# Will this change to a Trainium2 kernel pass its check?

The kernel runs 3 model parts in a row (glmedge, zamba, falcon3) on the 8 cores of one Trainium2 chip. It is written with Tile and Bass and kept as a source tree under src/, which a build step joins into one file. The check builds it, runs it in the instruction-level simulator with the race detector on, and compares the outputs with a reference. The source before the change passes.

## The change

~~~diff
--- a/src/common/partial.py
+++ b/src/common/partial.py
@@ -1,8 +1,8 @@
 from src.common import exchange, matmul
-def groups(k, n, b, banks, weights, features, sems):
+def groups(k, n, b, span, banks, weights, features, sems):
     pe, act, dve = sems
     message = k.t.m_part[:, n % 2]
-    for q in range(4):
+    for q in span:
         i = 4 * b + q
         ps, before = k.bank[banks[i % len(banks)]], i - len(banks)
         if before >= 0:
--- a/src/glmedge/down.py
+++ b/src/glmedge/down.py
@@ -1,18 +1,19 @@
 from src.common import exchange, norm, outputs, partial, stream, vectors
 from src.common.types import AF, OP
 from src.glmedge import plan
-def project(k, b):
+def project(k, b, span):
     t, s = k.t, k.s
-    if b == 0:
+    if (b, span[0]) == (0, 0):
         for i in range(3):
             k.pe.wait_ge(s.full[plan.WD[i]], plan.FULL_WD[i])
         k.pe.wait_ge(s.ffn_dve, 21)
     weights = lambda j: stream.view(k, plan.WD[j // 2], 2, 2048)[:, j % 2, :]
     features = [t.hid[:, j, b * 128:(b + 1) * 128] for j in range(6)]
-    partial.groups(k, b, b, (0, 1, 2, 3), weights, features, (s.down_pe, s.down_act, s.down_dve))
-    k.pool.wait_ge(s.down_act, 2 * b + 2)
-    k.pool.wait_ge(s.down_dve, 2 * b + 2)
-    exchange.send(k, exchange.PART, b, t.m_part[:, b % 2, :, 0:256], s.part_sent[b % 2])
+    partial.groups(k, b, b, span, (0, 1, 2, 3), weights, features, (s.down_pe, s.down_act, s.down_dve))
+    if span[-1] == 3:
+        k.pool.wait_ge(s.down_act, 2 * b + 2)
+        k.pool.wait_ge(s.down_dve, 2 * b + 2)
+        exchange.send(k, exchange.PART, b, t.m_part[:, b % 2, :, 0:256], s.part_sent[b % 2])
 def add(k, b):
     t, s, cols, ps = k.t, k.s, slice(b * 128, (b + 1) * 128), k.bank[6 + b % 2]
     k.pe.wait_ge(s.recv[exchange.PART][b], 16)
--- a/src/schedule.py
+++ b/src/schedule.py
@@ -9,6 +9,7 @@
 from src.zamba import loads as zloads
 from src.zamba import oproj as zoproj
 from src.zamba import prep as zprep
+FRONT, REAR = (0, 1), (2, 3)
 def start(k):
     vectors.gain(k)
     for b in range(3):
@@ -16,7 +17,7 @@
     vectors.angles(k)
     stream.emit(k, loads.first(k))
     vectors.load(k)
-    stream.emit(k, loads.rest(k) + zloads.loads(k) + floads.loads(k) + zloads.last(k) + floads.last(k))
+    stream.emit(k, loads.rest(k) + zloads.early(k) + zloads.gate(k) + floads.loads(k) + floads.last(k))
     k.act.preload_act_table_set(norm.TABLE)
     consts.emit(k)
     prep.gain(k)
@@ -75,32 +76,36 @@
         ffn.project(k, j)
         ffn.activate(k, j)
     zprep.emit(k)
-    for b in range(3):
-        down.project(k, b)
-        if b > 0:
-            down.add(k, b - 1)
-            if b > 1:
-                down.hand_over(k, 0)
+    down.project(k, 0, FRONT + REAR)
+    down.project(k, 1, FRONT + REAR)
+    down.add(k, 0)
+    down.project(k, 2, FRONT)
+    down.hand_over(k, 0)
+    down.project(k, 2, REAR)
+    down.add(k, 1)
 def zamba_front(k):
     project.statistics(k, 0)
-    project.project(k, 0)
+    project.project(k, 0, 0)
+    down.hand_over(k, 1)
+    project.project(k, 0, 1)
     dt.project(k, 0)
     down.add(k, 2)
     down.tell(k)
     project.spread(k, 0)
     project.scale(k, 0)
-    down.hand_over(k, 1)
-    down.store(k, 0)
     project.statistics(k, 1)
+    project.project(k, 1, 0)
     down.hand_over(k, 2)
-    project.project(k, 1)
+    for b in range(2):
+        down.store(k, b)
+    project.project(k, 1, 1)
     dt.project(k, 1)
     project.spread(k, 1)
     project.scale(k, 1)
-    down.store(k, 1)
     zprep.factors(k)
     project.statistics(k, 2)
-    project.project(k, 2)
+    project.project(k, 2, 0)
+    project.project(k, 2, 1)
     dt.project(k, 2)
     dt.softplus(k)
     project.spread(k, 2)
@@ -112,72 +117,74 @@
     dt.turn(k)
     for i in range(4, 6):
         conv.convolve(k, i)
-    project.gate(k, 0, 0)
-    project.gate(k, 0, 1)
     link.products(k)
-def zamba_back(k):
+    for part in range(2):
+        project.gate(k, 0, part)
     for r in range(3):
         link.values(k, r)
+def zamba_back(k):
+    turn = lambda *which: [keys.turn(k, i) for i in which]
     for g in range(2):
         scan.fade(k, 0, g, 0)
-        keys.turn(k, g)
     project.gate_silu(k, 0)
     project.gate(k, 1, 0)
     scan.mix(k, 0, 0)
     scan.mix(k, 0, 1)
     gate.emit(k, 0)
-    for b in range(3):
-        outputs.arrived(k, 0, b)
     scan.fade(k, 1, 0, 0)
     scan.fade(k, 1, 0, 1)
-    keys.turn(k, 2)
+    turn(0, 1)
+    zoproj.project(k, 0, FRONT)
+    gate.sums(k, 0)
+    zoproj.project(k, 0, REAR)
+    for b in range(3):
+        outputs.arrived(k, 0, b)
+    scan.fade(k, 1, 1, 0)
+    turn(2)
+    scan.fade(k, 1, 1, 1)
+    turn(3)
     project.gate(k, 1, 1)
-    scan.fade(k, 1, 1, 0)
-    keys.turn(k, 3)
-    gate.sums(k, 0)
-    zoproj.project(k, 0)
-    scan.fade(k, 1, 1, 1)
     project.gate_silu(k, 1)
-    project.gate(k, 2, 0)
     scan.mix(k, 1, 0)
     scan.mix(k, 1, 1)
     gate.emit(k, 1)
-    keys.turn(k, 4)
-    keys.turn(k, 5)
+    project.gate(k, 2, 0)
+    turn(4, 5)
+    zoproj.add(k, 0)
     for r in range(3):
         scan.fade(k, 2, 0, r)
-        keys.turn(k, 6 + r)
+        turn(6 + r)
+    tokens.emit(k)
+    zoproj.project(k, 1, FRONT)
+    gate.sums(k, 1)
+    zoproj.project(k, 1, REAR)
+    zoproj.store(k, 0)
+    turn(9, 10)
     project.gate(k, 2, 1)
-    gate.sums(k, 1)
-    zoproj.project(k, 1)
     project.gate_silu(k, 2)
-    for b in range(9, 13):
-        keys.turn(k, b)
-    zoproj.add(k, 0)
+    turn(11, 12)
     scan.mix(k, 2, 0)
-    for b in range(13, 16):
-        keys.turn(k, b)
-    tokens.emit(k)
-    zoproj.store(k, 0)
+    turn(13, 14, 15)
+    fqkv.statistics(k)
+    fqkv.project(k)
+    fqkv.rotate(k)
     for r in range(3):
         scan.fade(k, 2, 1, r)
     scan.mix(k, 2, 1)
     gate.emit(k, 2)
-    fqkv.statistics(k)
-    fqkv.project(k)
-    fqkv.rotate(k)
-    gate.sums(k, 2)
-    zoproj.project(k, 2)
     attend.scores(k)
     attend.softmax(k)
     zoproj.add(k, 1)
+    zoproj.project(k, 2, FRONT)
+    gate.sums(k, 2)
+    attend.turn(k)
+    zoproj.project(k, 2, REAR)
+    attend.mix(k)
+    foproj.project(k)
     zoproj.store(k, 1)
-    attend.turn(k)
-    attend.mix(k)
-    zoproj.add(k, 2)
-    foproj.project(k)
     for b in range(2):
         outputs.arrived(k, 1, b)
+    zoproj.add(k, 2)
     zoproj.store(k, 2)
     final.emit(k)
 def run(tc, ins, outs):
--- a/src/zamba/loads.py
+++ b/src/zamba/loads.py
@@ -1,22 +1,23 @@
 import concourse.bass as bass
 from src.common import exchange, stream
 from src.zamba import plan
-def loads(k):
+def _halves(k, slots, of, free):
+    out = []
+    for i, slot in enumerate(slots):
+        to = stream.view(k, slot, 8, 512)
+        out.append((slot, free[i], [(to[:, a:a + 4, :], of[:, 8 * i + a:8 * i + a + 4, :]) for a in (0, 4)]))
+    return out
+def early(k):
     s = k.s
     u, pair = k.ins["zamba_w_u"].rearrange("(k p) c -> p k c", p=128), k.pid // 2
     to = stream.view(k, plan.PG, 16, 128)
     out = [(plan.PG, (s.oproj_pe, 3), [(to[:, :, 64 * i:64 * i + 64], u[:, :, bass.ds(pair * 64 + c, 64)]) for i, c in enumerate((4096, 4352))])]
-    wide = ((plan.V, u[:, :, bass.ds(k.pid * 512, 512)], ((s.qkv_pe, 3), (s.ffn_pe, 3))),
-            (plan.Z, k.ins["zamba_w_z"].rearrange("(k p) c -> p k c", p=128), ((s.recv[exchange.X2][2], 16), None)))
-    for slots, of, free in wide:
-        for i, slot in enumerate(slots):
-            to = stream.view(k, slot, 8, 512)
-            out.append((slot, free[i], [(to[:, a:a + 4, :], of[:, 8 * i + a:8 * i + a + 4, :]) for a in (0, 4)]))
-    return out
-def last(k):
-    of, out = k.ins["zamba_w_o"].rearrange("(j p) c -> p j c", p=128), []
+    out += _halves(k, plan.V, u[:, :, bass.ds(k.pid * 512, 512)], ((s.qkv_pe, 3), (s.ffn_pe, 3)))
+    of = k.ins["zamba_w_o"].rearrange("(j p) c -> p j c", p=128)
     for i, slot in enumerate(plan.O):
         to = stream.view(k, slot, 2, 2048)
-        out.append((slot, None, [(to[:, j], of[:, 2 * i + j]) for j in range(2)]))
+        out.append((slot, (s.ffn_pe, (7, 11)[i]), [(to[:, j], of[:, 2 * i + j]) for j in range(2)]))
     return out
+def gate(k):
+    return _halves(k, plan.Z, k.ins["zamba_w_z"].rearrange("(k p) c -> p k c", p=128), ((k.s.recv[exchange.X2][2], 16), None))
 
--- a/src/zamba/oproj.py
+++ b/src/zamba/oproj.py
@@ -1,15 +1,17 @@
 from src.common import exchange, norm, outputs, partial, stream
 from src.common.types import OP
 from src.zamba import plan
-def project(k, b):
+def project(k, b, span):
     t, s = k.t, k.s
-    if b == 0:
+    if (b, span[0]) == (0, 0):
         for slot in plan.O:
             k.pe.wait_ge(s.full[slot], plan.FULL)
         k.pe.wait_ge(s.lk_act, 3)
     k.pe.wait_ge(s.gt_dve, 4 * b + 4)
     weights = lambda j: stream.view(k, plan.O[j // 2], 2, 2048)[:, j % 2, :]
-    partial.groups(k, 3 + b, b, (6, 7), weights, [t.mg[:, b % 2, j, :] for j in range(4)], (s.zo_pe, s.zo_act, s.zo_dve))
+    partial.groups(k, 3 + b, b, span, (6, 7), weights, [t.mg[:, b % 2, j, :] for j in range(4)], (s.zo_pe, s.zo_act, s.zo_dve))
+    if span[-1] < 3:
+        return
     if b == 0:
         k.pool.wait_ge(s.credit[1], 16)
     k.pool.wait_ge(s.zo_act, 2 * b + 2)
--- a/src/zamba/project.py
+++ b/src/zamba/project.py
@@ -5,20 +5,22 @@
     return stream.view(k, slots[c // 8], 8, 512)[:, c % 8, cols]
 def _x(k, c, b):
     return exchange.place(k, exchange.X2, b)[:, c // 2, c % 2 * 128:c % 2 * 128 + 128]
-def project(k, b):
+def project(k, b, part):
     s = k.s
-    if b == 0:
-        for slot in (plan.PG, *plan.V):
-            k.pe.wait_ge(s.full[slot], plan.FULL)
-        k.pe.wait_ge(s.down_act, 6)
-        k.pe.wait_ge(s.down_dve, 6)
-    elif b == 2:
-        k.pe.wait_ge(s.zu_dve, 2)
-    k.pe.wait_ge(s.recv[exchange.X2][b], 16)
-    for j in range(4):
+    if part == 0:
+        if b == 0:
+            for slot in (plan.PG, *plan.V):
+                k.pe.wait_ge(s.full[slot], plan.FULL)
+            k.pe.wait_ge(s.down_act, 6)
+            k.pe.wait_ge(s.down_dve, 6)
+        elif b == 2:
+            k.pe.wait_ge(s.zu_dve, 2)
+        k.pe.wait_ge(s.recv[exchange.X2][b], 16)
+    for j in (2 * part, 2 * part + 1):
         matmul.run(k, k.bank[b % 2][:, j * 128:(j + 1) * 128], [(_weights(k, plan.V, c, slice(j * 128, j * 128 + 128)), _x(k, c, b)) for c in range(16)])
-    w = stream.view(k, plan.PG, 16, 128)
-    matmul.run(k, k.bank[2 + b % 2][:, 0:128], [(w[:, c, :], _x(k, c, b)) for c in range(16)]).then_inc(s.zp_pe, 1)
+    if part:
+        w = stream.view(k, plan.PG, 16, 128)
+        matmul.run(k, k.bank[2 + b % 2][:, 0:128], [(w[:, c, :], _x(k, c, b)) for c in range(16)]).then_inc(s.zp_pe, 1)
 def statistics(k, b):
     k.act.wait_ge(k.s.recv[exchange.X2][b], 16)
     k.act.preload_act_table_set(norm.TABLE)
~~~

## Review

The diff reorders src/schedule.py, splits the projections into spans and moves weight loads ahead of others. This look at src/schedule.py asks in which order the stages up to down.project are called, before the change.

~~~text
$ cat -n src/schedule.py | sed -n '1,80p'
1	from src.common import consts, norm, outputs, stream, vectors
2	from src.common.kernel import Kernel
3	from src.glmedge import attention, down, ffn, loads, oproj, prep, qkv
4	from src.falcon3 import attend, final, keys, tokens
5	from src.falcon3 import loads as floads
6	from src.falcon3 import oproj as foproj
7	from src.falcon3 import qkv as fqkv
8	from src.zamba import conv, dt, gate, link, project, scan
9	from src.zamba import loads as zloads
10	from src.zamba import oproj as zoproj
11	from src.zamba import prep as zprep
12	def start(k):
13	    vectors.gain(k)
14	    for b in range(3):
15	        prep.fetch(k, b)
16	    vectors.angles(k)
17	    stream.emit(k, loads.first(k))
18	    vectors.load(k)
19	    stream.emit(k, loads.rest(k) + zloads.loads(k) + floads.loads(k) + zloads.last(k) + floads.last(k))
20	    k.act.preload_act_table_set(norm.TABLE)
21	    consts.emit(k)
22	    prep.gain(k)
23	def glmedge(k):
24	    prep.warm(k, 24)
25	    for b in range(3):
26	        prep.transpose(k, b)
27	        prep.statistics(k, b)
28	    prep.double(k)
29	    prep.turn_tables(k)
30	    norm.spread(k, 0, 5, 6, 3)
31	    prep.scale_tables(k)
32	    prep.warm(k, 40)
33	    qkv.project(k, 0, 0)
34	    qkv.project(k, 0, 1)
35	    qkv.values(k, 0)
36	    qkv.project(k, 1, 0)
37	    qkv.rotate(k, 0)
38	    qkv.project(k, 1, 1)
39	    qkv.values(k, 1)
40	    attention.scores(k, 0)
41	    attention.softmax(k, 0)
42	    prep.own(k)
43	    qkv.project(k, 2, 0)
44	    qkv.rotate(k, 1)
45	    attention.transpose(k, 0)
46	    qkv.project(k, 2, 1)
47	    attention.scores(k, 1)
48	    attention.mix(k, 0)
49	    attention.softmax(k, 1)
50	    qkv.rotate(k, 2)
51	    qkv.values(k, 2)
52	    attention.scores(k, 2)
53	    attention.transpose(k, 1)
54	    attention.mix(k, 1)
55	    attention.softmax(k, 2)
56	    attention.transpose(k, 2)
57	    attention.mix(k, 2)
58	    for b in range(3):
59	        oproj.project(k, b)
60	        oproj.residual(k, b)
61	        if b > 0:
62	            oproj.hand_over(k, b - 1)
63	    oproj.hand_over(k, 2)
64	    oproj.tell(k)
65	    ffn.statistics(k, 0)
66	    ffn.project_block(k, 0)
67	    ffn.spread(k, 0)
68	    ffn.activate_block(k, 0)
69	    for b in (1, 2):
70	        ffn.statistics(k, b)
71	        ffn.project_block(k, b)
72	        ffn.spread(k, b)
73	        ffn.activate_block(k, b)
74	    for j in range(2, 6):
75	        ffn.project(k, j)
76	        ffn.activate(k, j)
77	    zprep.emit(k)
78	    for b in range(3):
79	        down.project(k, b)
80	        if b > 0:
~~~

The stages up to ffn.project come before zprep.emit and down.project; lines 78-80 loop over the down blocks. The diff moves the down.hand_over calls between the halves of projections and places down.add anew. This look at src/glmedge/down.py asks which banks, tiles and semaphore counts add, hand_over, tell and store use.

~~~text
$ cat -n src/glmedge/down.py | sed -n '1,60p'
1	from src.common import exchange, norm, outputs, partial, stream, vectors
2	from src.common.types import AF, OP
3	from src.glmedge import plan
4	def project(k, b):
5	    t, s = k.t, k.s
6	    if b == 0:
7	        for i in range(3):
8	            k.pe.wait_ge(s.full[plan.WD[i]], plan.FULL_WD[i])
9	        k.pe.wait_ge(s.ffn_dve, 21)
10	    weights = lambda j: stream.view(k, plan.WD[j // 2], 2, 2048)[:, j % 2, :]
11	    features = [t.hid[:, j, b * 128:(b + 1) * 128] for j in range(6)]
12	    partial.groups(k, b, b, (0, 1, 2, 3), weights, features, (s.down_pe, s.down_act, s.down_dve))
13	    k.pool.wait_ge(s.down_act, 2 * b + 2)
14	    k.pool.wait_ge(s.down_dve, 2 * b + 2)
15	    exchange.send(k, exchange.PART, b, t.m_part[:, b % 2, :, 0:256], s.part_sent[b % 2])
16	def add(k, b):
17	    t, s, cols, ps = k.t, k.s, slice(b * 128, (b + 1) * 128), k.bank[6 + b % 2]
18	    k.pe.wait_ge(s.recv[exchange.PART][b], 16)
19	    k.pe.wait_ge(s.ffn_dve, 17)
20	    if b == 2:
21	        k.pe.wait_ge(s.ss_dve, 4)
22	    partial.add(k, exchange.PART, b, ps[:, 0:256]).then_inc(s.add_pe, 1)
23	    k.dve.wait_ge(s.add_pe, b + 1)
24	    k.dve.tensor_tensor(out=t.x2[:, :, cols], in0=ps[:, 0:256].rearrange("p (m t) -> p m t", m=2), in1=t.x1[:, :, cols], op=OP.add).then_inc(s.x2_dve, 1)
25	    k.dve.wait_ge(s.x2_dve, 3 * b + 1)
26	    for m in range(2):
27	        k.dve.tensor_scalar(out=t.m_x2[:, b, m * 128:(m + 1) * 128], in0=t.x2[:, m, cols], scalar1=t.vec[:, vectors.ZA + m:vectors.ZA + m + 1], scalar2=None, op0=OP.mult).then_inc(s.x2_dve, 1)
28	    k.act.wait_ge(s.x2_dve, 3 * b + 1)
29	    k.act.wait_ge(s.ss_pe, (2, 3, 4)[b])
30	    k.act.activation(t.sq[:, b % 2], t.x2[:, :, cols], AF.Square).then_inc(s.x2_act, 1)
31	def hand_over(k, b):
32	    s, ps = k.s, k.bank[6 + b % 2]
33	    k.pe.wait_ge(s.x2_act, b + 1)
34	    norm.partial(k, k.t.sq[:, b % 2], ps[:, 256:257])
35	    norm.attach(k, 4 + b, ps[:, 256:257], k.t.m_x2[:, b, 256:])
36	    if b == 0:
37	        k.pool.wait_ge(s.credit[0], 16)
38	    k.pool.wait_ge(s.ss_dve, 4 + b)
39	    k.pool.wait_ge(s.x2_dve, 3 * b + 3)
40	    exchange.send(k, exchange.X2, b, k.t.m_x2[:, b, :], s.sent)
41	def store(k, b):
42	    k.pe.wait_ge(k.s.bc_act, 7 + b)
43	    k.pe.wait_ge(k.s.x2_dve, 3 * b + 1)
44	    outputs.turn(k, 0, b, k.t.x2, k.bank[5][:])
45	    outputs.send(k, 0, b)
46	def tell(k):
47	    k.pool.wait_ge(k.s.add_pe, 3)
48	    exchange.tell(k, 1, exchange.PART)
~~~

Lines 41-43 of src/glmedge/down.py make store on PE wait for bc_act 7 + b before bank 5. The diff moves store(1) ahead of project.spread(1). Line 35 calls norm.attach. Which engine increments bc_act and ss_dve in src/common/norm.py?

~~~text
$ cat -n src/common/norm.py | sed -n '1,60p'
1	from src.common.types import AF, F32
2	TABLE = "natural_log_exp_and_others"
3	PLAN = [
4	    ("ss", "state", 13824, [128, 12], F32), ("rs", "state", 13888, [128, 12], F32), ("eight", "state", 13952, [128, 8], F32),
5	    ("bc", "state", 9216, [128, 6, 128], F32),
6	]
7	def gathered(k, n, parts, width, eps):
8	    k.act.wait_ge(k.s.norm_act, 3 * n - 3)
9	    k.act.activation(k.t.eight[:], parts, AF.Copy, accum_out=k.t.ss[:, n:n + 1]).then_inc(k.s.norm_act, 1)
10	    root(k, slice(n, n + 1), width, eps, 3 * n - 2)
11	def root(k, cols, width, eps, before):
12	    t, s = k.t, k.s
13	    k.act.wait_ge(s.norm_act, before)
14	    k.act.activation(t.rs[:, cols], t.ss[:, cols], AF.Ln, bias=eps[:], scale=1.0 / width).then_inc(s.norm_act, 1)
15	    k.act.wait_ge(s.norm_act, before + 1)
16	    k.act.activation(t.rs[:, cols], t.rs[:, cols], AF.Exp, scale=-0.5).then_inc(s.norm_act, 1)
17	def spread(k, n, bank, ready, count=1, first=0):
18	    t, s, ps = k.t, k.s, k.bank[bank][:, first:first + 128 * count]
19	    k.pe.wait_ge(s.norm_act, ready)
20	    k.pe.wait_ge(s.bc_act, n)
21	    for i in range(count):
22	        last = k.pe.matmul(ps[:, i * 128:(i + 1) * 128], t.rs[:, n + i:n + i + 1].to_broadcast([128, 128]), t.identf[:], start=True, stop=True)
23	    last.then_inc(s.norm_pe, count)
24	    k.act.wait_ge(s.norm_pe, n + count)
25	    k.act.copy(t.bc[:, n % 6:n % 6 + count, :], ps.rearrange("p (i t) -> p i t", i=count)).then_inc(s.bc_act, count)
26	def partial(k, squares, out, last=True):
27	    blocks = squares.shape[1]
28	    for m in range(blocks):
29	        ins = k.pe.matmul(out, squares[:, m, :], k.t.ones[:, 0:1], start=m == 0, stop=m == blocks - 1)
30	    if last:
31	        ins.then_inc(k.s.ss_pe, 1)
32	def attach(k, count, ps, message):
33	    k.dve.wait_ge(k.s.ss_pe, count)
34	    k.dve.tensor_copy(message.bitcast(F32), ps).then_inc(k.s.ss_dve, 1)
~~~

This grep asks for the complete list of users of bc_act and of every norm.spread call over src/, since store(1) would now stand before project.spread(1).

~~~text
$ grep -rnE 'bc_act|norm\.spread|bc_pe|norm\.rstd|norm\.attach' src
src/schedule.py:30:    norm.spread(k, 0, 5, 6, 3)
src/common/norm.py:20:    k.pe.wait_ge(s.bc_act, n)
src/common/norm.py:25:    k.act.copy(t.bc[:, n % 6:n % 6 + count, :], ps.rearrange("p (i t) -> p i t", i=count)).then_inc(s.bc_act, count)
src/common/sems.py:5:    prep_pe prep_dve tab_dve tab_pe tab_act own_act own_pool stat_act norm_act norm_pe bc_act
src/zamba/project.py:29:    norm.spread(k, 6 + b, 5, 18 + 3 * b)
src/zamba/project.py:33:    k.dve.wait_ge(s.bc_act, 7 + b)
src/zamba/gate.py:31:        k.pe.wait_ge(s.bc_act, 9)
src/zamba/oproj.py:28:    norm.spread(k, 9 + b, 5, 27 + 3 * b, first=256)
src/zamba/oproj.py:29:    k.dve.wait_ge(s.bc_act, 10 + b)
src/glmedge/down.py:35:    norm.attach(k, 4 + b, ps[:, 256:257], k.t.m_x2[:, b, 256:])
src/glmedge/down.py:42:    k.pe.wait_ge(k.s.bc_act, 7 + b)
src/glmedge/ffn.py:14:    norm.spread(k, 3 + b, 5, 3 * b + 9)
src/glmedge/ffn.py:53:    k.dve.wait_ge(s.bc_act, 4 + b)
src/glmedge/prep.py:42:    k.dve.wait_ge(k.s.bc_act, 3)
src/glmedge/oproj.py:37:    norm.attach(k, b + 1, ps[:, 256:257], k.t.m_x1[:, b, 256:])
~~~

src/common/norm.py lines 19-25 show ACT incrementing bc_act after PE increments norm_pe; ss_dve comes from DVE at line 34, outside spread. The grep lists project.py line 29 with index 6 + b. With which index does spread(1) of src/zamba/project.py call norm.spread?

~~~text
$ cat -n src/zamba/project.py | sed -n '1,60p'
1	from src.common import exchange, matmul, norm, stream
2	from src.common.types import AF, OP
3	from src.zamba import plan
4	def _weights(k, slots, c, cols):
5	    return stream.view(k, slots[c // 8], 8, 512)[:, c % 8, cols]
6	def _x(k, c, b):
7	    return exchange.place(k, exchange.X2, b)[:, c // 2, c % 2 * 128:c % 2 * 128 + 128]
8	def project(k, b):
9	    s = k.s
10	    if b == 0:
11	        for slot in (plan.PG, *plan.V):
12	            k.pe.wait_ge(s.full[slot], plan.FULL)
13	        k.pe.wait_ge(s.down_act, 6)
14	        k.pe.wait_ge(s.down_dve, 6)
15	    elif b == 2:
16	        k.pe.wait_ge(s.zu_dve, 2)
17	    k.pe.wait_ge(s.recv[exchange.X2][b], 16)
18	    for j in range(4):
19	        matmul.run(k, k.bank[b % 2][:, j * 128:(j + 1) * 128], [(_weights(k, plan.V, c, slice(j * 128, j * 128 + 128)), _x(k, c, b)) for c in range(16)])
20	    w = stream.view(k, plan.PG, 16, 128)
21	    matmul.run(k, k.bank[2 + b % 2][:, 0:128], [(w[:, c, :], _x(k, c, b)) for c in range(16)]).then_inc(s.zp_pe, 1)
22	def statistics(k, b):
23	    k.act.wait_ge(k.s.recv[exchange.X2][b], 16)
24	    k.act.preload_act_table_set(norm.TABLE)
25	    norm.gathered(k, 6 + b, exchange.sums(k, exchange.X2, b), 2048, k.t.eps5)
26	def spread(k, b):
27	    if b > 0:
28	        k.pe.wait_ge(k.s.out_act, b)
29	    norm.spread(k, 6 + b, 5, 18 + 3 * b)
30	def scale(k, b):
31	    t, s, cols = k.t, k.s, slice(4 + b * 128, 132 + b * 128)
32	    k.dve.wait_ge(s.zc_dve, 21)
33	    k.dve.wait_ge(s.bc_act, 7 + b)
34	    k.dve.wait_ge(s.zp_pe, b + 1)
35	    k.dve.tensor_tensor(out=t.u[:, 0:4, cols], in0=k.bank[b % 2][:].rearrange("p (j t) -> p j t", j=4), in1=t.bc[:, b, :].unsqueeze(1).to_broadcast([128, 4, 128]), op=OP.mult).then_inc(s.zu_dve, 1)
36	    k.dve.tensor_tensor(out=t.u[:, 4, cols], in0=k.bank[2 + b % 2][:, 0:128], in1=t.bc[:, b, :], op=OP.mult).then_inc(s.zu_dve, 1)
37	def gate(k, b, part):
38	    s = k.s
39	    if part == 0:
40	        if b == 0:
41	            for slot in plan.Z:
42	                k.pe.wait_ge(s.full[slot], plan.FULL)
43	            k.pe.wait_ge(s.cv_dve, 3)
44	        else:
45	            k.pe.wait_ge(s.z_dve, 2 * b - 1)
46	    for j in (2 * part, 2 * part + 1):
47	        last = matmul.run(k, k.bank[0][:, j * 128:(j + 1) * 128], [(_weights(k, plan.Z, c, slice(j * 128, j * 128 + 128)), _x(k, c, b)) for c in range(16)])
48	    if part:
49	        last.then_inc(s.z_pe, 1)
50	def gate_silu(k, b):
51	    t, s = k.t, k.s
52	    k.dve.wait_ge(s.z_pe, b + 1)
53	    k.dve.wait_ge(s.z_dve, 2 * b)
54	    k.dve.wait_ge(s.cv_pe, 6)
55	    k.dve.tensor_tensor(out=t.zs[:].rearrange("p (j t) -> p j t", j=4), in0=k.bank[0][:].rearrange("p (j t) -> p j t", j=4),
56	                        in1=t.bc[:, b, :].unsqueeze(1).to_broadcast([128, 4, 128]), op=OP.mult).then_inc(s.z_dve, 1)
57	    k.act.wait_ge(s.z_dve, 2 * b + 1)
58	    k.act.wait_ge(s.cv_dve, 6)
59	    k.act.activation(t.th[:], t.zs[:], AF.Tanh, scale=0.5).then_inc(s.z_act, 1)
60	    k.dve.wait_ge(s.z_act, b + 1)
~~~

The spread index at src/zamba/project.py line 29 gives 7 for block 1. This look at src/schedule.py asks where store(1) and spread(1) stand before the change.

~~~text
$ cat -n src/schedule.py | sed -n '78,150p'
78	    for b in range(3):
79	        down.project(k, b)
80	        if b > 0:
81	            down.add(k, b - 1)
82	            if b > 1:
83	                down.hand_over(k, 0)
84	def zamba_front(k):
85	    project.statistics(k, 0)
86	    project.project(k, 0)
87	    dt.project(k, 0)
88	    down.add(k, 2)
89	    down.tell(k)
90	    project.spread(k, 0)
91	    project.scale(k, 0)
92	    down.hand_over(k, 1)
93	    down.store(k, 0)
94	    project.statistics(k, 1)
95	    down.hand_over(k, 2)
96	    project.project(k, 1)
97	    dt.project(k, 1)
98	    project.spread(k, 1)
99	    project.scale(k, 1)
100	    down.store(k, 1)
101	    zprep.factors(k)
102	    project.statistics(k, 2)
103	    project.project(k, 2)
104	    dt.project(k, 2)
105	    dt.softplus(k)
106	    project.spread(k, 2)
107	    project.scale(k, 2)
108	    down.store(k, 2)
109	    dt.run(k)
110	    for i in range(4):
111	        conv.convolve(k, i)
112	    dt.turn(k)
113	    for i in range(4, 6):
114	        conv.convolve(k, i)
115	    project.gate(k, 0, 0)
116	    project.gate(k, 0, 1)
117	    link.products(k)
118	def zamba_back(k):
119	    for r in range(3):
120	        link.values(k, r)
121	    for g in range(2):
122	        scan.fade(k, 0, g, 0)
123	        keys.turn(k, g)
124	    project.gate_silu(k, 0)
125	    project.gate(k, 1, 0)
126	    scan.mix(k, 0, 0)
127	    scan.mix(k, 0, 1)
128	    gate.emit(k, 0)
129	    for b in range(3):
130	        outputs.arrived(k, 0, b)
131	    scan.fade(k, 1, 0, 0)
132	    scan.fade(k, 1, 0, 1)
133	    keys.turn(k, 2)
134	    project.gate(k, 1, 1)
135	    scan.fade(k, 1, 1, 0)
136	    keys.turn(k, 3)
137	    gate.sums(k, 0)
138	    zoproj.project(k, 0)
139	    scan.fade(k, 1, 1, 1)
140	    project.gate_silu(k, 1)
141	    project.gate(k, 2, 0)
142	    scan.mix(k, 1, 0)
143	    scan.mix(k, 1, 1)
144	    gate.emit(k, 1)
145	    keys.turn(k, 4)
146	    keys.turn(k, 5)
147	    for r in range(3):
148	        scan.fade(k, 2, 0, r)
149	        keys.turn(k, 6 + r)
150	    project.gate(k, 2, 1)
~~~

This hazard depends on whether k.pe keeps program order or a scheduler may move a later instruction ahead of a wait. This grep over src/ asks for the places that define the engines, clear semaphores or set scheduling.

~~~text
$ grep -rnE 'self\.pe|\bclear|priority|schedul|reorder|norm_pe|tile_critical|setattr|self\.act' src
src/main.py:1:from src import schedule
src/main.py:16:    schedule.run(tc, ins, outs)
src/schedule.py:187:    with tc.tile_critical(name="stack", done=done):
src/common/norm.py:23:    last.then_inc(s.norm_pe, count)
src/common/norm.py:24:    k.act.wait_ge(s.norm_pe, n + count)
src/common/arena.py:29:            setattr(tensors, name, tensor)
src/common/sems.py:5:    prep_pe prep_dve tab_dve tab_pe tab_act own_act own_pool stat_act norm_act norm_pe bc_act
src/common/sems.py:20:        setattr(s, name, tc.alloc_semaphore(name))
src/common/kernel.py:5:        self.pe, self.act, self.dve = tc.nc.tensor, tc.nc.scalar, tc.nc.vector
~~~

The grep shows kernel.py line 5 binding k.pe to the tensor engine and schedule.py line 187 opening tile_critical. project.py line 29 is the block-1 increment path, and old schedule.py has spread(1) at 98 and store(1) at 100. Which parts does the critical block hold, and in which call order?

~~~text
$ cat -n src/schedule.py | sed -n '150,196p'
150	    project.gate(k, 2, 1)
151	    gate.sums(k, 1)
152	    zoproj.project(k, 1)
153	    project.gate_silu(k, 2)
154	    for b in range(9, 13):
155	        keys.turn(k, b)
156	    zoproj.add(k, 0)
157	    scan.mix(k, 2, 0)
158	    for b in range(13, 16):
159	        keys.turn(k, b)
160	    tokens.emit(k)
161	    zoproj.store(k, 0)
162	    for r in range(3):
163	        scan.fade(k, 2, 1, r)
164	    scan.mix(k, 2, 1)
165	    gate.emit(k, 2)
166	    fqkv.statistics(k)
167	    fqkv.project(k)
168	    fqkv.rotate(k)
169	    gate.sums(k, 2)
170	    zoproj.project(k, 2)
171	    attend.scores(k)
172	    attend.softmax(k)
173	    zoproj.add(k, 1)
174	    zoproj.store(k, 1)
175	    attend.turn(k)
176	    attend.mix(k)
177	    zoproj.add(k, 2)
178	    foproj.project(k)
179	    for b in range(2):
180	        outputs.arrived(k, 1, b)
181	    zoproj.store(k, 2)
182	    final.emit(k)
183	def run(tc, ins, outs):
184	    k = Kernel(tc, ins, outs)
185	    k.stage = outputs.staging(k)
186	    done = {}
187	    with tc.tile_critical(name="stack", done=done):
188	        start(k)
189	        glmedge(k)
190	        zamba_front(k)
191	        zamba_back(k)
192	        finish(k)
193	        done.update(outputs.done(k))
194	    outputs.store(k)
195	def finish(k):
196	    s = k.s
~~~

Two further hazards are the load order and the split of the groups. This look at src/common/partial.py, imported by down.py line 1, asks whether a count or a bank reuse wait there depends on all four groups being issued together.

~~~text
$ cat -n src/common/partial.py | sed -n '1,40p'
1	from src.common import exchange, matmul
2	def groups(k, n, b, banks, weights, features, sems):
3	    pe, act, dve = sems
4	    message = k.t.m_part[:, n % 2]
5	    for q in range(4):
6	        i = 4 * b + q
7	        ps, before = k.bank[banks[i % len(banks)]], i - len(banks)
8	        if before >= 0:
9	            k.pe.wait_ge(act if before % 2 == 0 else dve, before // 2 + 1)
10	        for j in range(4):
11	            cols = slice((4 * q + j) * 128, (4 * q + j + 1) * 128)
12	            last = matmul.run(k, ps[:, j * 128:(j + 1) * 128], [(weights(f)[:, cols], x) for f, x in enumerate(features)])
13	        last.then_inc(pe, 1)
14	        out, of = message[:, 2 * q:2 * q + 2, 0:256], ps[:].rearrange("p (s c) -> p s c", s=2)
15	        engine = k.act if q % 2 == 0 else k.dve
16	        engine.wait_ge(pe, i + 1)
17	        if q < 2 and n >= 2:
18	            engine.wait_ge(k.s.part_sent[n % 2], 16 * (n // 2))
19	        if q % 2 == 0:
20	            k.act.copy(out, of).then_inc(act, 1)
21	        else:
22	            k.dve.tensor_copy(out, of).then_inc(dve, 1)
23	def add(k, kind, b, out):
24	    parts = exchange.place(k, kind, b)
25	    for r in range(8):
26	        last = k.pe.matmul(out, k.t.ident[:], parts[:, r, 0:256], start=r == 0, stop=r == 7)
27	    return last
~~~

The diff places the plan.O loads after waits on ffn_pe 7 and 11 and before plan.Z and the Falcon loads. This grep asks which slots PG, V, Z, O, WD and the later weights share, and where ffn_pe is incremented.

~~~text
$ grep -rnE '^(PG|V|Z|O|WD|WG|WU|W[A-Z]*|FULL[A-Z_]*|[A-Z_]+(, [A-Z_]+)*) = |ffn_pe|queue|s\.full' src
src/main.py:2:ALL = ("core_a", "core_b", "hbm")
src/main.py:3:QUAD = ("core_a", "core_b")
src/common/norm.py:2:TABLE = "natural_log_exp_and_others"
src/common/norm.py:3:PLAN = [
src/common/outputs.py:2:PLAN = [("nat", "state", 12288, [128, 3, 256], BF16)]
src/common/arena.py:7:FIRST, END = 16512, 229344
src/common/arena.py:8:CONST = FIRST
src/common/arena.py:9:STATE = CONST + 7168
src/common/arena.py:10:MESSAGE = STATE + 14080
src/common/arena.py:11:GATHER = MESSAGE + 17536
src/common/arena.py:12:WEIGHTS = GATHER + exchange.BYTES
src/common/arena.py:13:KEYS = WEIGHTS + stream.LATE * stream.SLOT_BYTES
src/common/arena.py:14:SCRATCH = KEYS + 18720
src/common/arena.py:15:REGIONS = {
src/common/stream.py:3:SLOTS, SLOT_BYTES, LATE = 12, 8192, 11
src/common/stream.py:4:PLAN = [
src/common/stream.py:21:            k.sp.dma_start(out=out, in_=source).then_inc(k.s.full[slot], 16)
src/common/consts.py:2:PLAN = [
src/common/consts.py:8:IDENT, PERM, TRI, MASKS, PICK, QM = 10, 12, 3, 5, 9, 10
src/common/util.py:6:OP, AF, AX = mybir.AluOpType, mybir.ActivationFunctionType, mybir.AxisListType
src/common/util.py:7:GROUPS = [list(range(8))]
src/common/vectors.py:3:PLAN = [
src/common/vectors.py:8:GM, ZA, GO, FA, COS, SIN, TAPS = 0, 2, 4, 8, 10, 11, 12
src/common/vectors.py:9:SMALL = 16 * 17
src/common/exchange.py:3:KIND = ("mix", "x1", "part", "x2", "zpart")
src/common/exchange.py:4:TO_EACH = (False, False, True, False, True)
src/common/exchange.py:5:WIDTH = (256, 258, 258, 258, 258)
src/common/exchange.py:6:BYTES = 3 * 3 * 8 * 258 * 2
src/common/exchange.py:7:SPARE = 12384
src/common/exchange.py:8:CREDITS = 2
src/common/exchange.py:9:PLAN = [
src/common/sems.py:3:NAMES = """
src/common/sems.py:9:    ffn_pe ffn_dve ffn_act down_pe down_dve down_act add_pe x2_dve x2_act
src/common/sems.py:22:    s.full = ring("full", stream.SLOTS)
src/common/types.py:3:OP, AF, AX = mybir.AluOpType, mybir.ActivationFunctionType, mybir.AxisListType
src/common/types.py:4:GROUPS = [list(range(8))]
src/common/types.py:5:T = 384
src/build.py:13:SRC = Path(__file__).resolve().parent
src/build.py:14:NAME = (SRC / "NAME").read_text().strip()
src/build.py:15:FUNCS = (ast.FunctionDef, ast.AsyncFunctionDef, ast.Lambda)
(79 lines in all)
~~~

down.store calls outputs.turn on bank 5 at line 44 of src/glmedge/down.py, and project.spread waits for out_act if b > 0. This look at src/common/outputs.py asks who increments out_act and whether its counts depend on the new place of store.

~~~text
$ cat -n src/common/outputs.py | sed -n '1,45p'
1	from src.common.types import BF16, I32
2	PLAN = [("nat", "state", 12288, [128, 3, 256], BF16)]
3	def staging(k):
4	    return [[k.nc.dram_tensor(f"y{i}_{b}", [128, 2048], BF16, addr_space="Shared") for b in range(3)] for i in range(2)]
5	def turn(k, i, b, own, ps):
6	    half = ps.bitcast(BF16)
7	    for m in range(2):
8	        last = k.pe.transpose(half[:, m * 128:(m + 1) * 128], own[:, m, b * 128:(b + 1) * 128], k.t.ident[:])
9	    last.then_inc(k.s.out_pe, 1)
10	    k.act.wait_ge(k.s.out_pe, 3 * i + b + 1)
11	    if i == 1:
12	        k.act.wait_ge(k.s.y_sent, 48)
13	    k.act.copy(k.t.nat[:, b, :], half[:, 0:256]).then_inc(k.s.out_act, 1)
14	def send(k, i, b):
15	    k.pool.wait_ge(k.s.out_act, 3 * i + b + 1)
16	    k.pool.remote_dma_broadcast_einops(k.stage[i][b][:, :].bitcast(I32), k.t.nat[:, b, :].bitcast(I32), remote_sem=k.s.y_here[3 * i + b], local_sem=k.s.y_sent, repeat="R p c -> S p (R c)")
17	def arrived(k, i, b):
18	    k.pool.wait_ge(k.s.y_here[3 * i + b], 32)
19	    k.pool.engine_nop().then_inc(k.s.y_done[3 * i + b], 1)
20	def store(k):
21	    for i in range(2):
22	        for b in range(3):
23	            k.sp.dma_start(out=k.outs[i][b * 128:(b + 1) * 128, :], in_=k.stage[i][b][:, :])
24	    k.sp.dma_start(out=k.outs[2][:, :], in_=k.t.yo[:])
25	def done(k):
26	    s = k.s
27	    out = {(s.y_done[3 * i + b], 1): [k.stage[i][b][:, :]] for i in range(2) for b in range(3)}
28	    out[(s.yo_done, 2)] = [k.t.yo[:]]
29	    rest = [t[:] for t in k.placed if t.name != k.t.yo.name] + [b[:] for b in k.bank]
30	    for engine, sem in ((k.pe, s.end_pe), (k.act, s.end_act), (k.dve, s.end_dve), (k.pool, s.end_pool)):
31	        engine.drain().then_inc(sem, 1)
32	        out[(sem, 1)] = rest
33	    return out
~~~

partial.py lines 5-20 keep counts per group index i, and outputs.py line 13 has ACT raising out_act in store. The slot listing was cut off at 40 lines. Which slot numbers and ffn_pe counts govern the moved loads?

~~~text
$ grep -rnE 's\.ffn_pe|^(PG|V|Z|O|W[A-Z]*|QKV|G|U)[A-Z, ]* = |engine_order|s\.bc_act' src
src/common/norm.py:20:    k.pe.wait_ge(s.bc_act, n)
src/common/norm.py:25:    k.act.copy(t.bc[:, n % 6:n % 6 + count, :], ps.rearrange("p (i t) -> p i t", i=count)).then_inc(s.bc_act, count)
src/common/arena.py:11:GATHER = MESSAGE + 17536
src/common/arena.py:12:WEIGHTS = GATHER + exchange.BYTES
src/common/util.py:6:OP, AF, AX = mybir.AluOpType, mybir.ActivationFunctionType, mybir.AxisListType
src/common/util.py:7:GROUPS = [list(range(8))]
src/common/vectors.py:8:GM, ZA, GO, FA, COS, SIN, TAPS = 0, 2, 4, 8, 10, 11, 12
src/common/exchange.py:5:WIDTH = (256, 258, 258, 258, 258)
src/common/types.py:3:OP, AF, AX = mybir.AluOpType, mybir.ActivationFunctionType, mybir.AxisListType
src/common/types.py:4:GROUPS = [list(range(8))]
src/zamba/project.py:33:    k.dve.wait_ge(s.bc_act, 7 + b)
src/zamba/gate.py:31:        k.pe.wait_ge(s.bc_act, 9)
src/zamba/plan.py:17:PG, V, Z, O = 2, (1, 3), (4, 5), (6, 7)
src/zamba/loads.py:9:    wide = ((plan.V, u[:, :, bass.ds(k.pid * 512, 512)], ((s.qkv_pe, 3), (s.ffn_pe, 3))),
src/zamba/oproj.py:29:    k.dve.wait_ge(s.bc_act, 10 + b)
src/glmedge/down.py:42:    k.pe.wait_ge(k.s.bc_act, 7 + b)
src/glmedge/plan.py:15:WKV, WQ, WO, WGU, WD = 0, 1, 2, 3, (9, 10, 0)
src/glmedge/ffn.py:27:    last.then_inc(s.ffn_pe, 1)
src/glmedge/ffn.py:42:        last.then_inc(s.ffn_pe, 1)
src/glmedge/ffn.py:53:    k.dve.wait_ge(s.bc_act, 4 + b)
src/glmedge/ffn.py:54:    k.dve.wait_ge(s.ffn_pe, b + 1)
src/glmedge/ffn.py:62:        k.dve.wait_ge(s.ffn_pe, 2 * j + up)
src/glmedge/prep.py:42:    k.dve.wait_ge(k.s.bc_act, 3)
src/falcon3/loads.py:13:    out = _cache(k, plan.K, "k_past", ((s.ffn_pe, 11), read))
~~~

The last grep showed slots 6 and 7 for plan.O and 4 and 5 for plan.Z, with ffn_pe raised at ffn.py lines 27 and 42; it did not show who used slots 6 and 7 before, so the load hazard stays open. The bc_act sites agree with the earlier complete list: ACT at norm.py line 25 is the only increment. Does the run stop where store(1) waits for 8?

## Verdict

1. The change splits the down, u and Zamba output projections, moves weight loads, and puts down.store(0) and down.store(1) before project.project(k, 1, 1), hence before project.spread(k, 1).
2. store(b) makes PE wait for bc_act 7 + b (down.py 42), so store(1) needs 8. The grep over src/ shows one increment, norm.py 25, on ACT.
3. Spreads run in order: 0 with count 3 (schedule.py 30), 3 + b (ffn.py 14), 6 + b (project.py 29). After spread(0) bc_act is 3 + 3 + 1 = 7. The eighth comes from spread(1), whose ACT copy waits for norm_pe 8 (norm.py 24), raised by a PE matmul (norm.py 22-23).
4. Before, spread(1) stood at schedule.py 98 and store(1) at 100, so that matmul preceded the wait. Now the matmul stands behind the wait on PE: PE waits for ACT, and ACT waits for PE. This weighs most and fires, provided each engine keeps call order, which is likely but was not read in the library.
5. Split groups: partial.py 6-20 counts by i = 4 * b + q, so down's bank waits and counts survive the split. The interleaving of PSUM banks 6 and 7 in the Zamba output projection with gate.sums was not read and stays open.
6. Loads: slots 6 and 7 now wait for ffn_pe 7 and 11; earlier users of those slots were not read. Open, but secondary to step 4.

Forecast: deadlock.

## The check

~~~text
tile_stack_glmedge_zamba_falcon3.py: 40 modules, 1511 lines
E   concourse.bass_interp.DeadlockException: Deadlock detected!
Core 3 deadlocked waiting for Sem121 (bc_act), sem=7 is_ge 8 in I-2427
Core 3 deadlocked waiting for Sem121 (bc_act), sem=7 is_ge 8 in I-2506
Core 3 deadlocked waiting for Sem191 (out_pe), sem=1 is_ge 2 in I-2431
Core 3 deadlocked waiting for Sem192 (out_act), sem=1 is_ge 2 in I-2433
Core 3 deadlocked waiting for Sem151 (zp_pe), sem=1 is_ge 3 in I-297
(cores stuck: [0, 1, 2, 3, 4, 5, 6, 7]; every core's waits and its program are in check.log)
1 failed
~~~

## Finding the cause

The run stopped with bc_act at 7 and a wait for 8, as well as out_pe at 1 and out_act at 1 waiting for 2. This grep over check.log asks which engines hold the two bc_act waits on core 3 and which other waits stand with them.

~~~text
$ grep -rnE 'Core 3 deadlocked|I-2427\b|I-2506\b|I-2431\b|I-2433\b|I-297\b' check.log
17: Core 3 deadlocked waiting for Sem121 (bc_act), sem=7 is_ge 8 in instruction I-2427
18: Core 3 deadlocked waiting for Sem121 (bc_act), sem=7 is_ge 8 in instruction I-2506
19: Core 3 deadlocked waiting for Sem191 (out_pe), sem=1 is_ge 2 in instruction I-2431
20: Core 3 deadlocked waiting for Sem192 (out_act), sem=1 is_ge 2 in instruction I-2433
21: Core 3 deadlocked waiting for Sem151 (zp_pe), sem=1 is_ge 3 in instruction I-297
1674: Core 5 deadlocked waiting for Sem121 (bc_act), sem=7 is_ge 8 in instruction I-2427
1675: Core 5 deadlocked waiting for Sem121 (bc_act), sem=7 is_ge 8 in instruction I-2506
1676: Core 5 deadlocked waiting for Sem191 (out_pe), sem=1 is_ge 2 in instruction I-2431
1677: Core 5 deadlocked waiting for Sem192 (out_act), sem=1 is_ge 2 in instruction I-2433
1678: Core 5 deadlocked waiting for Sem151 (zp_pe), sem=1 is_ge 3 in instruction I-297
1734: Core 4 deadlocked waiting for Sem121 (bc_act), sem=7 is_ge 8 in instruction I-2427
1735: Core 4 deadlocked waiting for Sem121 (bc_act), sem=7 is_ge 8 in instruction I-2506
1736: Core 4 deadlocked waiting for Sem191 (out_pe), sem=1 is_ge 2 in instruction I-2431
1737: Core 4 deadlocked waiting for Sem192 (out_act), sem=1 is_ge 2 in instruction I-2433
1738: Core 4 deadlocked waiting for Sem151 (zp_pe), sem=1 is_ge 3 in instruction I-297
2455: Core 1 deadlocked waiting for Sem121 (bc_act), sem=7 is_ge 8 in instruction I-2427
2456: Core 1 deadlocked waiting for Sem121 (bc_act), sem=7 is_ge 8 in instruction I-2506
2457: Core 1 deadlocked waiting for Sem191 (out_pe), sem=1 is_ge 2 in instruction I-2431
2458: Core 1 deadlocked waiting for Sem192 (out_act), sem=1 is_ge 2 in instruction I-2433
2459: Core 1 deadlocked waiting for Sem151 (zp_pe), sem=1 is_ge 3 in instruction I-297
(81 lines in all)
~~~

The stopped counts match a wait in store(1). This look at src/schedule.py, now holding the change, asks for the exact lines of zamba_front around the store loop and spread(1) to place the store after its increment.

~~~text
$ cat -n src/schedule.py | sed -n '78,124p'
78	    zprep.emit(k)
79	    down.project(k, 0, FRONT + REAR)
80	    down.project(k, 1, FRONT + REAR)
81	    down.add(k, 0)
82	    down.project(k, 2, FRONT)
83	    down.hand_over(k, 0)
84	    down.project(k, 2, REAR)
85	    down.add(k, 1)
86	def zamba_front(k):
87	    project.statistics(k, 0)
88	    project.project(k, 0, 0)
89	    down.hand_over(k, 1)
90	    project.project(k, 0, 1)
91	    dt.project(k, 0)
92	    down.add(k, 2)
93	    down.tell(k)
94	    project.spread(k, 0)
95	    project.scale(k, 0)
96	    project.statistics(k, 1)
97	    project.project(k, 1, 0)
98	    down.hand_over(k, 2)
99	    for b in range(2):
100	        down.store(k, b)
101	    project.project(k, 1, 1)
102	    dt.project(k, 1)
103	    project.spread(k, 1)
104	    project.scale(k, 1)
105	    zprep.factors(k)
106	    project.statistics(k, 2)
107	    project.project(k, 2, 0)
108	    project.project(k, 2, 1)
109	    dt.project(k, 2)
110	    dt.softplus(k)
111	    project.spread(k, 2)
112	    project.scale(k, 2)
113	    down.store(k, 2)
114	    dt.run(k)
115	    for i in range(4):
116	        conv.convolve(k, i)
117	    dt.turn(k)
118	    for i in range(4, 6):
119	        conv.convolve(k, i)
120	    link.products(k)
121	    for part in range(2):
122	        project.gate(k, 0, part)
123	    for r in range(3):
124	        link.values(k, r)
~~~

check.log shows I-2427 on PE waiting for bc_act 8 and I-2506 on DVE waiting for the same count. schedule.py lines 99-100 issue store(1) before spread(1) at line 103. Does the kernel pass with store(0) kept at its new place and store(1) moved past scale(1)?

The message names bc_act at 7 where 8 is needed, in I-2427 on PE and I-2506 on DVE. The PE wait is in store(1), whose bound is 7 + b. The eighth increment is the ACT copy of spread(1), norm.py line 25, which waits for norm_pe 8 from the PE matmul at lines 22-23. The changed schedule.py issues store(1) in the loop at lines 99-100, ahead of project.spread(1) at line 103. The matmul stands behind that wait on PE, and the count stays at 7. ACT then stops in I-2431 on out_pe 2, the transpose of store(1). The replaced loop set this off: earlier, store(1) came after spread(1) and scale(1).

~~~diff
--- a/src/schedule.py
+++ b/src/schedule.py
@@ -96,12 +96,12 @@
     project.statistics(k, 1)
     project.project(k, 1, 0)
     down.hand_over(k, 2)
-    for b in range(2):
-        down.store(k, b)
+    down.store(k, 0)
     project.project(k, 1, 1)
     dt.project(k, 1)
     project.spread(k, 1)
     project.scale(k, 1)
+    down.store(k, 1)
     zprep.factors(k)
     project.statistics(k, 2)
     project.project(k, 2, 0)
~~~

The kernel likely passes. spread(1) needs out_act 1 from store(0), which stays before it, and raises bc_act to 8 for store(1). spread(2) needs out_act 2, and store(1) precedes it. A second fault in the load order or the interleaved output projection was not excluded by reading.

~~~text
tile_stack_glmedge_zamba_falcon3.py: 40 modules, 1511 lines
E   concourse.bass_interp.DeadlockException: Deadlock detected!
Core 1 deadlocked waiting for Sem182 (kt_pe), sem=6 is_ge 8 in I-309
Core 1 deadlocked waiting for Sem121 (bc_act), sem=9 is_ge 10 in I-3324
Core 1 deadlocked waiting for Sem139 (ss_dve), sem=7 is_ge 8 in I-3309
Core 1 deadlocked waiting for Sem181 (x3_dve), sem=0 is_ge 2 in I-3417
Core 1 deadlocked waiting for Sem120 (norm_pe), sem=9 is_ge 10 in I-3322
(cores stuck: [0, 1, 2, 3, 4, 5, 6, 7]; every core's waits and its program are in check.log)
1 failed
~~~

The kernel does not pass yet: store(1) is cleared, as bc_act reached 9, but ss_dve stops at 7 and norm_pe at 9. This grep asks what each engine of core 1 holds, in particular PE.

~~~text
$ grep -rnE 'Core 1 deadlocked|^ *[^ ]*I-(309|3324|3309|3417|3322|310|311):' check.log
17: Core 1 deadlocked waiting for Sem182 (kt_pe), sem=6 is_ge 8 in instruction I-309
18: Core 1 deadlocked waiting for Sem121 (bc_act), sem=9 is_ge 10 in instruction I-3324
19: Core 1 deadlocked waiting for Sem139 (ss_dve), sem=7 is_ge 8 in instruction I-3309
20: Core 1 deadlocked waiting for Sem181 (x3_dve), sem=0 is_ge 2 in instruction I-3417
21: Core 1 deadlocked waiting for Sem120 (norm_pe), sem=9 is_ge 10 in instruction I-3322
28: I-310:  SP DMACopy out=[dt.bfloat16@timed_kernel/weights_133_set+34816:[[45056, 128], [1, 2048]]] in=[dt.bfloat16@falcon3_w_o_set+262144:[[2048, 128], [1, 2048]]] queue=qSPDynamicHW mode=Copy oob_is_err=True cce_op=AluOpType.bypass single_packet=False ant_dge_precooked=True  update:S[full8]+=16 layer=timed_kernel
291: I-310:  SP DMACopy out=[dt.bfloat16@timed_kernel/weights_133_set+34816:[[45056, 128], [1, 2048]]] in=[dt.bfloat16@falcon3_w_o_set+262144:[[2048, 128], [1, 2048]]] queue=qSPDynamicHW mode=Copy oob_is_err=True cce_op=AluOpType.bypass single_packet=False ant_dge_precooked=True  update:S[full8]+=16 layer=timed_kernel
527: I-310:  SP DMACopy out=[dt.bfloat16@timed_kernel/weights_133_set+34816:[[45056, 128], [1, 2048]]] in=[dt.bfloat16@falcon3_w_o_set+262144:[[2048, 128], [1, 2048]]] queue=qSPDynamicHW mode=Copy oob_is_err=True cce_op=AluOpType.bypass single_packet=False ant_dge_precooked=True  update:S[full8]+=16 layer=timed_kernel
592: I-310:  SP DMACopy out=[dt.bfloat16@timed_kernel/weights_133_set+34816:[[45056, 128], [1, 2048]]] in=[dt.bfloat16@falcon3_w_o_set+262144:[[2048, 128], [1, 2048]]] queue=qSPDynamicHW mode=Copy oob_is_err=True cce_op=AluOpType.bypass single_packet=False ant_dge_precooked=True  update:S[full8]+=16 layer=timed_kernel
1427: I-310:  SP DMACopy out=[dt.bfloat16@timed_kernel/weights_133_set+34816:[[45056, 128], [1, 2048]]] in=[dt.bfloat16@falcon3_w_o_set+262144:[[2048, 128], [1, 2048]]] queue=qSPDynamicHW mode=Copy oob_is_err=True cce_op=AluOpType.bypass single_packet=False ant_dge_precooked=True  update:S[full8]+=16 layer=timed_kernel
1802: I-310:  SP DMACopy out=[dt.bfloat16@timed_kernel/weights_133_set+34816:[[45056, 128], [1, 2048]]] in=[dt.bfloat16@falcon3_w_o_set+262144:[[2048, 128], [1, 2048]]] queue=qSPDynamicHW mode=Copy oob_is_err=True cce_op=AluOpType.bypass single_packet=False ant_dge_precooked=True  update:S[full8]+=16 layer=timed_kernel
(54 lines in all)
~~~

The waits name ss_dve 8 and bc_act 10; the earlier grep placed the wait for bc_act 10 + b at src/zamba/oproj.py line 29. This look asks what project, add and store of that file wait for.

~~~text
$ cat -n src/zamba/oproj.py | sed -n '1,50p'
1	from src.common import exchange, norm, outputs, partial, stream
2	from src.common.types import OP
3	from src.zamba import plan
4	def project(k, b, span):
5	    t, s = k.t, k.s
6	    if (b, span[0]) == (0, 0):
7	        for slot in plan.O:
8	            k.pe.wait_ge(s.full[slot], plan.FULL)
9	        k.pe.wait_ge(s.lk_act, 3)
10	    k.pe.wait_ge(s.gt_dve, 4 * b + 4)
11	    weights = lambda j: stream.view(k, plan.O[j // 2], 2, 2048)[:, j % 2, :]
12	    partial.groups(k, 3 + b, b, span, (6, 7), weights, [t.mg[:, b % 2, j, :] for j in range(4)], (s.zo_pe, s.zo_act, s.zo_dve))
13	    if span[-1] < 3:
14	        return
15	    if b == 0:
16	        k.pool.wait_ge(s.credit[1], 16)
17	    k.pool.wait_ge(s.zo_act, 2 * b + 2)
18	    k.pool.wait_ge(s.zo_dve, 2 * b + 2)
19	    k.pool.wait_ge(s.ss_dve, 7 + b)
20	    exchange.send(k, exchange.ZPART, b, t.m_part[:, (3 + b) % 2], s.part_sent[(3 + b) % 2])
21	def add(k, b):
22	    t, s, cols, ps = k.t, k.s, slice(b * 128, (b + 1) * 128), k.bank[5]
23	    k.act.wait_ge(s.recv[exchange.ZPART][b], 16)
24	    k.act.preload_act_table_set(norm.TABLE)
25	    norm.gathered(k, 9 + b, exchange.sums(k, exchange.ZPART, b), 4096, t.eps5)
26	    k.pe.wait_ge(s.recv[exchange.ZPART][b], 16)
27	    k.pe.wait_ge(s.ss_dve, min(8 + b, 9))
28	    k.pe.wait_ge(s.out_act, 3 + b)
29	    partial.add(k, exchange.ZPART, b, ps[:, 0:256]).then_inc(s.za_pe, 1)
30	    norm.spread(k, 9 + b, 5, 27 + 3 * b, first=256)
31	    k.dve.wait_ge(s.bc_act, 10 + b)
32	    k.dve.wait_ge(s.x3_dve, 2 * b)
33	    k.dve.tensor_tensor(out=t.zy[:], in0=ps[:, 0:256].rearrange("p (m t) -> p m t", m=2), in1=t.bc[:, 3 + b, :].unsqueeze(1).to_broadcast([128, 2, 128]), op=OP.mult).then_inc(s.x3_dve, 1)
34	    k.dve.wait_ge(s.x3_dve, 2 * b + 1)
35	    k.dve.tensor_tensor(out=t.x3[:, :, cols], in0=t.zy[:], in1=t.x2[:, :, cols], op=OP.add).then_inc(s.x3_dve, 1)
36	def store(k, b):
37	    k.pe.wait_ge(k.s.x3_dve, 2 * b + 2)
38	    outputs.turn(k, 1, b, k.t.x3, k.bank[5][:])
39	    outputs.send(k, 1, b)
~~~

The ss_dve wait needs its place in the new order. This look at src/schedule.py asks how zoproj.project, gate.sums, zoproj.add and tokens.emit follow one another in zamba_back after the change.

~~~text
$ cat -n src/schedule.py | sed -n '120,192p'
120	    link.products(k)
121	    for part in range(2):
122	        project.gate(k, 0, part)
123	    for r in range(3):
124	        link.values(k, r)
125	def zamba_back(k):
126	    turn = lambda *which: [keys.turn(k, i) for i in which]
127	    for g in range(2):
128	        scan.fade(k, 0, g, 0)
129	    project.gate_silu(k, 0)
130	    project.gate(k, 1, 0)
131	    scan.mix(k, 0, 0)
132	    scan.mix(k, 0, 1)
133	    gate.emit(k, 0)
134	    scan.fade(k, 1, 0, 0)
135	    scan.fade(k, 1, 0, 1)
136	    turn(0, 1)
137	    zoproj.project(k, 0, FRONT)
138	    gate.sums(k, 0)
139	    zoproj.project(k, 0, REAR)
140	    for b in range(3):
141	        outputs.arrived(k, 0, b)
142	    scan.fade(k, 1, 1, 0)
143	    turn(2)
144	    scan.fade(k, 1, 1, 1)
145	    turn(3)
146	    project.gate(k, 1, 1)
147	    project.gate_silu(k, 1)
148	    scan.mix(k, 1, 0)
149	    scan.mix(k, 1, 1)
150	    gate.emit(k, 1)
151	    project.gate(k, 2, 0)
152	    turn(4, 5)
153	    zoproj.add(k, 0)
154	    for r in range(3):
155	        scan.fade(k, 2, 0, r)
156	        turn(6 + r)
157	    tokens.emit(k)
158	    zoproj.project(k, 1, FRONT)
159	    gate.sums(k, 1)
160	    zoproj.project(k, 1, REAR)
161	    zoproj.store(k, 0)
162	    turn(9, 10)
163	    project.gate(k, 2, 1)
164	    project.gate_silu(k, 2)
165	    turn(11, 12)
166	    scan.mix(k, 2, 0)
167	    turn(13, 14, 15)
168	    fqkv.statistics(k)
169	    fqkv.project(k)
170	    fqkv.rotate(k)
171	    for r in range(3):
172	        scan.fade(k, 2, 1, r)
173	    scan.mix(k, 2, 1)
174	    gate.emit(k, 2)
175	    attend.scores(k)
176	    attend.softmax(k)
177	    zoproj.add(k, 1)
178	    zoproj.project(k, 2, FRONT)
179	    gate.sums(k, 2)
180	    attend.turn(k)
181	    zoproj.project(k, 2, REAR)
182	    attend.mix(k)
183	    foproj.project(k)
184	    zoproj.store(k, 1)
185	    for b in range(2):
186	        outputs.arrived(k, 1, b)
187	    zoproj.add(k, 2)
188	    zoproj.store(k, 2)
189	    final.emit(k)
190	def run(tc, ins, outs):
191	    k = Kernel(tc, ins, outs)
192	    k.stage = outputs.staging(k)
~~~

gate.sums stands between the halves of zoproj.project, and the verdict left that open. This look at src/zamba/gate.py asks what emit and sums wait for and which counts they raise.

~~~text
$ cat -n src/zamba/gate.py | sed -n '1,60p'
1	from src.common import norm
2	from src.common.types import AF, F32, OP
3	def emit(k, b):
4	    t, s, cols = k.t, k.s, slice(b * 128, (b + 1) * 128)
5	    four = lambda a: a.rearrange("p (j t) -> p j t", j=4)
6	    wide = lambda a: a.unsqueeze(2).to_broadcast([128, 4, 128])
7	    k.dve.wait_ge(s.zc_dve, 26)
8	    k.dve.wait_ge(s.cv_pe, 6)
9	    k.dve.wait_ge(s.gt_dve, 4 * b)
10	    k.dve.tensor_tensor(out=four(t.skipv[:]), in0=t.uT[:, :, cols], in1=wide(t.skip[:]), op=OP.mult).then_inc(s.gt_dve, 1)
11	    k.dve.wait_ge(s.mx_pe, 2 * b + 2)
12	    k.dve.wait_ge(s.gt_dve, 4 * b + 1)
13	    k.dve.tensor_tensor(out=t.ga[:], in0=k.bank[4][:], in1=t.skipv[:], op=OP.add).then_inc(s.gt_dve, 1)
14	    k.dve.wait_ge(s.gt_dve, 4 * b + 2)
15	    k.dve.wait_ge(s.z_dve, 2 * b + 2)
16	    k.dve.wait_ge(s.gt_act, b)
17	    k.dve.tensor_tensor(out=t.gg[:], in0=t.ga[:], in1=t.sz[:, b % 2, :], op=OP.mult).then_inc(s.gt_dve, 1)
18	    k.dve.wait_ge(s.gt_dve, 4 * b + 3)
19	    if b == 0:
20	        k.dve.wait_ge(s.sent, 16 * 9)
21	    elif b == 2:
22	        k.dve.wait_ge(s.zo_pe, 4)
23	    k.dve.tensor_tensor(out=t.mg[:, b % 2], in0=four(t.gg[:]), in1=wide(t.go[:]), op=OP.mult).then_inc(s.gt_dve, 1)
24	    k.act.wait_ge(s.gt_dve, 4 * b + 3)
25	    k.act.wait_ge(s.ss_pe, 6 + b)
26	    k.act.activation(t.gq[:].rearrange("p j t -> p (j t)"), t.gg[:], AF.Square, scale=0.5).then_inc(s.gt_act, 1)
27	def sums(k, b):
28	    s, ps = k.s, k.bank[5][:, 384 + b:385 + b]
29	    k.pe.wait_ge(s.gt_act, b + 1)
30	    if b == 0:
31	        k.pe.wait_ge(s.bc_act, 9)
32	        k.pe.wait_ge(s.out_act, 3)
33	    norm.partial(k, k.t.gq[:], ps)
34	    k.dve.wait_ge(s.ss_pe, 7 + b)
35	    k.dve.wait_ge(s.part_sent[(3 + b) % 2], 16 * ((3 + b) // 2))
36	    k.dve.tensor_copy(k.t.m_part[:, (3 + b) % 2, :, 256:258].bitcast(F32), ps.unsqueeze(1).to_broadcast([128, 8, 1])).then_inc(s.ss_dve, 1)
~~~

oproj.py line 27 makes PE in add(0) wait for ss_dve 8, yet gate.sums(1), whose DVE copy raises it, stands at schedule.py line 159, after add(0) at 153; add(1) at 177 likewise waits for 9 before sums(2) at 179. This grep searches docs for PSUM banks and races.

~~~text
$ grep -rnE '[Pp][Ss][Uu][Mm].*([Bb]ank|[Cc]ollision|[Zz]ero.?region|race)|([Bb]ank|pending.?zero|[Rr]ace).*[Pp][Ss][Uu][Mm]' docs
(library or docs, not printed)
~~~

This grep searches lib/concourse for PSUM banks, collisions or races.

~~~text
$ grep -rnE 'bank.*(collision|race|conflict|overlap)|(collision|race|conflict|overlap).*bank|psum_bank|zero_region' lib/concourse
(library or docs, not printed)
~~~

In the new order tokens.emit stands between add(0) and sums(1). This look at src/falcon3/tokens.py asks what PE waits for there.

~~~text
$ cat -n src/falcon3/tokens.py | sed -n '1,60p'
1	from src.common import vectors
2	from src.common.types import AF, F32, I32, OP
3	def emit(k):
4	    t, s, ps = k.t, k.s, k.bank[1]
5	    tok = t.x3[:, :, 0:64].rearrange("p m (i two) -> p m i two", two=2)[:, :, :, 1]
6	    gain = t.vec[:, vectors.FA:vectors.FA + 2].unsqueeze(2).to_broadcast([128, 2, 32])
7	    halves = lambda a: a.rearrange("p m (h i) -> p h m i", h=2)
8	    k.dve.wait_ge(s.z_pe, 3)
9	    k.dve.wait_ge(s.x3_dve, 2)
10	    k.dve.tensor_tensor(out=t.sx[:], in0=tok, in1=gain, op=OP.mult).then_inc(s.fx_dve, 1)
11	    k.act.wait_ge(s.z_pe, 3)
12	    k.act.wait_ge(s.x3_dve, 2)
13	    k.act.activation(t.fsq[:], tok, AF.Square).then_inc(s.fx_act, 1)
14	    k.pe.wait_ge(s.fx_act, 1)
15	    k.pe.wait_ge(s.kt_act, 8)
16	    for m in range(2):
17	        last = k.pe.matmul(ps[:, 0:32], t.ones[:], t.fsq[:, m, :], start=m == 0, stop=m == 1)
18	    last.then_inc(s.fx_pe, 1)
19	    k.dve.wait_ge(s.fx_dve, 1)
20	    k.act.wait_ge(s.fx_pe, 1)
21	    k.pool.wait_ge(s.x3_dve, 2)
22	    for d in range(4):
23	        to = t.m_x3[:, 2 * d:2 * d + 2, :]
24	        k.dve.tensor_copy(to[:, :, 0:32].rearrange("p h (m i) -> p h m i", m=2), halves(t.sx[:])).then_inc(s.fx_dve, 1)
25	        k.act.copy(to[:, :, 32:64].bitcast(F32), ps[:, 0:32].rearrange("p (h i) -> p h i", h=2)).then_inc(s.fx_act, 1)
26	        k.pool.tensor_copy(to[:, :, 64:96].rearrange("p h (m i) -> p h m i", m=2), halves(tok)).then_inc(s.fx_pool, 1)
27	    k.pool.wait_ge(s.fx_dve, 5)
28	    k.pool.wait_ge(s.fx_act, 5)
29	    k.pool.wait_ge(s.fx_pool, 4)
30	    k.pool.remote_dma_broadcast_einops(t.xr[:].bitcast(I32), t.m_x3[:].bitcast(I32), remote_sem=s.x3_here, local_sem=s.sent, rearrange="R p S f -> S p R f")
~~~

tokens.py lines 8-14 make ACT wait for z_pe 3 and PE for fx_act 1, while gate(2, 1), the z_pe 3 source, stands at schedule.py line 163 after tokens at 157. At which turns does kt_act rise?

~~~text
$ grep -rnE 'kt_(act|dve|pe)|k\.bank\[|def |x3_dve' src/falcon3
src/falcon3/tokens.py:3:def emit(k):
src/falcon3/tokens.py:4:    t, s, ps = k.t, k.s, k.bank[1]
src/falcon3/tokens.py:9:    k.dve.wait_ge(s.x3_dve, 2)
src/falcon3/tokens.py:12:    k.act.wait_ge(s.x3_dve, 2)
src/falcon3/tokens.py:15:    k.pe.wait_ge(s.kt_act, 8)
src/falcon3/tokens.py:21:    k.pool.wait_ge(s.x3_dve, 2)
src/falcon3/layer.py:3:def run(env, x3):
src/falcon3/final.py:3:def emit(k):
src/falcon3/final.py:16:        ps = k.bank[bank]
src/falcon3/loads.py:3:def _cache(k, slots, name, free):
src/falcon3/loads.py:10:def loads(k):
src/falcon3/loads.py:21:def last(k):
src/falcon3/loads.py:25:        out.append((slot, (k.s.kt_pe, 8 * i + 8), [(to[:, a], w[:, 2 * i + a, :]) for a in (0, 1)]))
src/falcon3/attend.py:4:def scores(k):
src/falcon3/attend.py:7:    k.pe.wait_ge(s.kt_dve, 8)
src/falcon3/attend.py:11:            last = k.pe.matmul(k.bank[1][0:32, 0:257], t.qm[:, c, b * 32:b * 32 + 32], t.kT[:, b, c, 0:257], start=b + c == 0, stop=b == 15 and c == 1)
src/falcon3/attend.py:13:def softmax(k):
src/falcon3/attend.py:14:    t, s, ps, st = k.t, k.s, k.bank[1][0:32, 0:257], k.t.fstat
src/falcon3/attend.py:26:def turn(k):
src/falcon3/attend.py:28:    half, row = k.bank[1][:].bitcast(BF16), k.bank[1][:, 64:96]
src/falcon3/attend.py:40:def mix(k):
src/falcon3/attend.py:41:    t, s, ps = k.t, k.s, k.bank[1]
src/falcon3/qkv.py:5:def statistics(k):
src/falcon3/qkv.py:14:def _weights(k, name, c0, c):
src/falcon3/qkv.py:18:def project(k):
src/falcon3/qkv.py:28:        last = matmul.run(k, k.bank[1][:, 16 * i:16 * i + 16], pairs)
src/falcon3/qkv.py:30:def rotate(k):
src/falcon3/qkv.py:36:    step(k.dve.tensor_tensor(out=t.fa[:], in0=k.bank[1][:, 0:128].rearrange("p (n i) -> p n i", n=8), in1=t.frs[:].unsqueeze(1).to_broadcast([128, 8, 16]), op=OP.mult))
src/falcon3/qkv.py:42:    k.dve.wait_ge(s.kt_act, 8)
src/falcon3/oproj.py:4:def project(k):
src/falcon3/oproj.py:5:    t, s, ps = k.t, k.s, k.bank[1]
src/falcon3/keys.py:4:def turn(k, b):
src/falcon3/keys.py:6:    half = k.bank[1][:].bitcast(BF16)
src/falcon3/keys.py:12:        k.pe.wait_ge((s.kt_act, s.kt_dve)[b % 2], (b + 1) // 2)
src/falcon3/keys.py:17:    last.then_inc(s.kt_pe, 1)
src/falcon3/keys.py:20:        k.dve.wait_ge(s.kt_pe, b + 1)
src/falcon3/keys.py:21:        k.dve.tensor_copy(out, of).then_inc(s.kt_dve, 1)
src/falcon3/keys.py:23:        k.act.wait_ge(s.kt_pe, b + 1)
src/falcon3/keys.py:24:        k.act.copy(out, of).then_inc(s.kt_act, 1)
~~~

kt_act rises once per odd turn (keys.py lines 12-24), so 8 needs turn 15, while tokens.emit stands after turn 8. Does the run complete with add(0), add(1) and tokens.emit behind the increments they need?

I-3309 on PE waits for ss_dve 8 and stands at 7. It is oproj.py line 27 in add(0): min(8 + 0, 9) = 8. The DVE copy at gate.py line 36 in sums(1) gives the eighth count after a PE matmul, but the changed schedule.py has add(0) at line 153 and sums(1) at 159. PE thus blocks itself, and spread leaves norm_pe at 9 and bc_act at 9. The same fault stands in add(1) at 177, which needs 9 from sums(2) at 179. tokens.emit at 157 has a cycle of its kind: PE waits for kt_act 8, reached at turn 15, and for fx_act 1, whose ACT instruction needs z_pe 3 from gate(2, 1) at 163. The change moved all three ahead of their producers.

~~~diff
--- a/src/schedule.py
+++ b/src/schedule.py
@@ -150,13 +150,12 @@
     gate.emit(k, 1)
     project.gate(k, 2, 0)
     turn(4, 5)
-    zoproj.add(k, 0)
     for r in range(3):
         scan.fade(k, 2, 0, r)
         turn(6 + r)
-    tokens.emit(k)
     zoproj.project(k, 1, FRONT)
     gate.sums(k, 1)
+    zoproj.add(k, 0)
     zoproj.project(k, 1, REAR)
     zoproj.store(k, 0)
     turn(9, 10)
@@ -165,6 +164,7 @@
     turn(11, 12)
     scan.mix(k, 2, 0)
     turn(13, 14, 15)
+    tokens.emit(k)
     fqkv.statistics(k)
     fqkv.project(k)
     fqkv.rotate(k)
@@ -174,9 +174,9 @@
     gate.emit(k, 2)
     attend.scores(k)
     attend.softmax(k)
-    zoproj.add(k, 1)
     zoproj.project(k, 2, FRONT)
     gate.sums(k, 2)
+    zoproj.add(k, 1)
     attend.turn(k)
     zoproj.project(k, 2, REAR)
     attend.mix(k)
~~~

The ss_dve, z_pe and kt_act waits each get their producer first, so this cycle should not recur. The kernel likely passes. A further fault in the moved weight loads, or a bank conflict between the later output projection and the attention stages, was not excluded by reading.

~~~text
tile_stack_glmedge_zamba_falcon3.py: 40 modules, 1511 lines
Relative error of output 0 in the simulator: 4.443e-03
Relative error of output 1 in the simulator: 6.683e-03
Relative error of output 2 in the simulator: 7.691e-03
1 passed
~~~

The fix was run again with one part left out at a time (lines of the changed kernel):
- src/schedule.py:99: needed; without it: E   concourse.bass_interp.DeadlockException: Deadlock detected!
- src/schedule.py:105: needed; without it: E   concourse._compat.FailWithoutRetryException: tile_critical(done=...) section critical_211_stack (traced at src/schedule.py:193): no instruction of the body reads or writes y0_1: name an access tha
- src/schedule.py:153: needed; without it: E   concourse.bass_interp.DeadlockException: Deadlock detected!
- src/schedule.py:157: needed; without it: E   concourse.bass_interp.DeadlockException: Deadlock detected!
- src/schedule.py:160: needed; without it: E   concourse.bass_interp.DeadlockException: Deadlock detected!
- src/schedule.py:168: needed; without it: E   concourse._compat.FailWithoutRetryException: tile_critical(done=...) section critical_211_stack (traced at src/schedule.py:193): no instruction of the body reads or writes timed_kernel/m_x3_193: n
- src/schedule.py:177: needed; without it: E   concourse.bass_interp.DeadlockException: Deadlock detected!
- src/schedule.py:180: needed; without it: E   concourse.bass_interp.DeadlockException: Deadlock detected!

## Why

The changed src/schedule.py issued down.store(1) before project.spread(1). There PE waits for bc_act 8, but the eighth increment is an ACT copy waiting for norm_pe 8 from spread(1)'s PE matmul, behind that wait. The first run stopped at bc_act 7. The first try cured only this; its forecast of a likely pass was wrong: zoproj.add(0) makes PE wait for ss_dve 8, which needs the later gate.sums(1), and that run stopped at ss_dve 7. The second try also moved add(1) and tokens.emit behind their producers and passed; leaving either old call in deadlocked, but with the call issued twice, so those cycles are not isolated. In the source before the change and in the version that passed, store(1) follows spread(1) and add(0) follows sums(1); the two runs stopped where one of these orders was reversed.

Read before the verdict: src/schedule.py:1-80, src/glmedge/down.py:1-60, src/common/norm.py:1-60, src/zamba/project.py:1-60, src/schedule.py:78-150, src/schedule.py:150-196, src/common/partial.py:1-40, src/common/outputs.py:1-45.
